# Will this change to a Trainium2 kernel pass its check?

The kernel runs 3 model parts in a row (t5enc, olmod, granited) on the 8 cores of one Trainium2 chip. It is written with Tile and Bass and kept as a source tree under src/, which a build step joins into one file. The check builds it, runs it in the instruction-level simulator with the race detector on, and compares the outputs with a reference. The source before the change passes.

## The change

~~~diff
--- a/src/olmod/plan.py
+++ b/src/olmod/plan.py
@@ -1,4 +1,4 @@
-from src.common.arena import Ring
+from src.common.arena import Ring, Zone
 from src.common.base import BF16, F32, KIB, N_CORES, bytes_of
 from src.common.exchange import Block
 from src.common.memory import ALIGN
@@ -26,6 +26,7 @@
     L.kt_new, L.r_qk = e("kt_new", [NG, GP, SG]), e("r_qk", [2, B], F32)
     L.v_new = spare("v_new", [NG, HD])
     masks(L, a.zone("h", 512))
+    softmax(L, Zone(a, ring[0], ring[2]))
     late_tiles(L, a.zone("f"))
     L.tp, L.ps = a.banks("olmod transposes"), a.banks("olmod")
 def early_rows(L, z):
@@ -52,13 +53,14 @@
     L.perm_f, L.perm = z("perm_f", [NR, NT, GP], F32), z("perm", [NR, NT, GP])
     L.cols = z("cols", [6], F32)
     L.eps = z("eps", [1], F32)
+def softmax(L, z):
+    L.mx, L.shift, L.sums = z("mx", [5], F32), z("shift", [1], F32), z("sums", [5], F32)
+    L.e, L.et = z("e", [NJ1 * 128]), z("et", [NJ1, PAIRS])
+    L.den, L.rden = z("den", [1], F32), z("rden", [PAIRS], F32)
 def late_tiles(L, z):
     sent = lambda name, width, dtype: aligned(L, z, name, [B, width], dtype)
     L.a_mine, L.b_mine = sent("a_mine", NL, BF16), sent("b_mine", ROW, F32)
     L.z_mine, L.d_mine = sent("z_mine", D, BF16), sent("d_mine", ROW, F32)
-    L.mx, L.shift, L.sums = z("mx", [5], F32), z("shift", [1], F32), z("sums", [5], F32)
-    L.e, L.et = z("e", [NJ1 * 128]), z("et", [NJ1, PAIRS])
-    L.den, L.rden = z("den", [1], F32), z("rden", [PAIRS], F32)
     L.mixt = z("mixt", [HL, B])
     L.mt_all, L.x1t = z("mt_all", [DC, B]), z("x1t", [DC, B])
     L.gains = z("gains", [2, NL], parts=B)
--- a/src/olmod/qkv.py
+++ b/src/olmod/qkv.py
@@ -8,7 +8,8 @@
 def transpose_x(L):
     ps = L.tp.tile([128, 1024], BF16, "tp")
     bank = blocks(ps, DC, B), ps[:, : DC * B]
-    transposed(L.nc, L.xt[:].rearrange("p c b -> p (c b)"), every(L.xn, DC), L.const.ident[:B, :B], bank)
+    out = L.xt[:].rearrange("p c b -> p (c b)")
+    transposed(L.nc, out, every(L.xn, DC), L.const.ident[:B, :B], bank, 1)
 def weight(L, n):
     return L.wqkv[n][:].rearrange("p (c n) -> p c n", c=DC)
 def project_qk(L):
--- a/src/schedule.py
+++ b/src/schedule.py
@@ -20,7 +20,7 @@
 """
 FEED_FORWARD = """
     F01 X2 F02 F03 X3 O4 O5 X4 F04 X5 olmod.allocate olmod.load_qkv G1 olmod.rows G2
-    olmod.load_keys:2 D0 G3 olmod.load_keys:4 D1 I0 olmod.x W0 G4 olmod.load_keys:5 olmod.turn_x
+    olmod.load_keys:2 D0 G3 olmod.load_keys:4 D1 I0 olmod.x W0 olmod.turn_x G4 olmod.load_keys:5
     I1 W1 olmod.queries G5 olmod.squares olmod.load_keys:7 olmod.load_values:9 olmod.masks
     olmod.tables olmod.rotation D2 D3 olmod.rotate D4 olmod.new_values D5 olmod.no_keys
     olmod.place_values olmod.load_keys:12 W2 W3 olmod.load_values:12 W4 W5 olmod.load_output
~~~

## Review

The diff moves the softmax tiles from zone "f" into a Zone built from ring[0] and ring[2] in src/olmod/plan.py. Which memory does ring denote there, and what is placed around the masks and late_tiles lines of the old source?

~~~text
$ cat -n src/olmod/plan.py | sed -n '1,75p'
1	from src.common.arena import Ring
2	from src.common.base import BF16, F32, KIB, N_CORES, bytes_of
3	from src.common.exchange import Block
4	from src.common.memory import ALIGN
5	from src.olmod.config import (
6	    B, D, DC, FH, FL, GP, HC, HD, HL, NG, NJ, NJ1, NL, NR, NT, PAIRS, SG,
7	)
8	from src.olmod.rows import ROW
9	W = 8 * KIB
10	GROUP = 4 * KIB
11	KT = NJ * 128 * 2
12	def allocate(L):
13	    a = L.arena
14	    L.v_dram = L.nc.dram_tensor("v_new_rows", [B, NL], BF16)
15	    first, b, c, d, e = (a.zone(z) for z in "abcde")
16	    L.at_w = first.slots(W, 3)
17	    early_rows(L, first)
18	    keys, tail = b.slots(GROUP, 6), c.slots(GROUP, 5)
19	    assert c.next == d.next, "zone d follows c"
20	    L.at_keys = [*keys, d.take(GROUP), *tail]
21	    L.at_values = [*d.slots(GROUP, 9), *e.slots(GROUP, 3)]
22	    L.at_gate_up = [*keys[::2], *L.at_w[1:], tail[0], tail[2], tail[4]]
23	    landings(L, e)
24	    ring, spare = e.slots(KT, 4), a.zone("g")
25	    L.kt_ring = Ring(a.tile, [*ring, *spare.slots(KT, 2)])
26	    L.kt_new, L.r_qk = e("kt_new", [NG, GP, SG]), e("r_qk", [2, B], F32)
27	    L.v_new = spare("v_new", [NG, HD])
28	    masks(L, a.zone("h", 512))
29	    late_tiles(L, a.zone("f"))
30	    L.tp, L.ps = a.banks("olmod transposes"), a.banks("olmod")
31	def early_rows(L, z):
32	    L.xn = z("xn", [D], parts=B)
33	    L.row_b, L.row_g = z("row_b", [6, 128], parts=1), z("row_g", [2, NL], parts=1)
34	    L.rot = z("rot", [128], F32)
35	    L.xt = z("xt", [DC, B])
36	    L.sq = z("sq", [2 * HL, B])
37	    L.ss_mine = z("ss_mine", [2 * B], F32, parts=1)
38	    L.at_vn, L.at_qt = z.next, z.next + 2 * NL
39	    L.qkg, L.qk_rot = z("qkg", [2 * HL, B], F32), z("qk_rot", [2 * HL, B], F32)
40	def aligned(L, z, name, shape, dtype):
41	    return L.arena.tile(name, shape, dtype, z.take(-(-bytes_of(shape[1:], dtype) // ALIGN) * ALIGN))
42	def landings(L, z):
43	    tile = lambda name, width, dtype: aligned(L, z, name, [B, N_CORES, width], dtype)
44	    L.a_all, L.b_all = tile("a_all", NL, BF16), tile("b_all", ROW, F32)
45	    L.z_all, L.d_all = tile("z_all", NL, BF16), tile("d_all", ROW, F32)
46	    every = (L.a_all, L.b_all, L.z_all, L.d_all)
47	    L.block = Block([t[:] for t in every], len(every))
48	def masks(L, z):
49	    L.mask_a = z("mask_a", [NT, GP])
50	    L.qm = z("qm", [NR, NT, 32])
51	    L.mask_b = z("mask_b", [5, GP, SG])
52	    L.perm_f, L.perm = z("perm_f", [NR, NT, GP], F32), z("perm", [NR, NT, GP])
53	    L.cols = z("cols", [6], F32)
54	    L.eps = z("eps", [1], F32)
55	def late_tiles(L, z):
56	    sent = lambda name, width, dtype: aligned(L, z, name, [B, width], dtype)
57	    L.a_mine, L.b_mine = sent("a_mine", NL, BF16), sent("b_mine", ROW, F32)
58	    L.z_mine, L.d_mine = sent("z_mine", D, BF16), sent("d_mine", ROW, F32)
59	    L.mx, L.shift, L.sums = z("mx", [5], F32), z("shift", [1], F32), z("sums", [5], F32)
60	    L.e, L.et = z("e", [NJ1 * 128]), z("et", [NJ1, PAIRS])
61	    L.den, L.rden = z("den", [1], F32), z("rden", [PAIRS], F32)
62	    L.mixt = z("mixt", [HL, B])
63	    L.mt_all, L.x1t = z("mt_all", [DC, B]), z("x1t", [DC, B])
64	    L.gains = z("gains", [2, NL], parts=B)
65	    L.ss_a, L.r_a, L.diag = z("ss_a", [1], F32, B), z("r_a", [1], F32, B), z("diag", [B], parts=B)
66	    L.junk = [z(f"junk{n}", [128], parts=B) for n in range(2)]
67	    L.hid = [z(f"hid{k}", [HC], parts=B) for k in range(2)]
68	    L.hidt = [z(f"hidt{k}", [FH, B]) for k in range(2)]
69	    L.ss_m = z("ss_m", [1], F32, B)
70	def results(L):
71	    tile, at = L.arena.tile, L.at_values
72	    L.x1n = tile("x1n", [B, N_CORES, NL], F32, at[9])
73	    L.res = tile("res", [B, D], BF16, at[11])
74	    L.sg = tile("sg", [B, 2, FL // 2], F32, at[8])
~~~

ring holds slots of KT bytes in zone e, and kt_ring takes the four of them and two of zone g; the softmax zone would span from the first slot to the third. Where across src/ are kt_ring, Ring, Zone, the transposed helper and the tiles being moved used?

~~~text
$ grep -rnE 'kt_ring|\bRing\b|class Zone|Zone\(|def transposed|transposed\(|L\.(mx|shift|sums|e|et|den|rden)\b' src
src/olmod/mlp.py:20:    transposed(L.nc, L.hidt[half][:], [L.hid[half][:, cols] for cols in HIDDEN[half]], L.const.ident[:B, :B], bank, 1 - half)
src/olmod/attn.py:8:    L.kt[g] = kt = L.kt_ring.tile([128, NJ, 128], BF16, "kt")
src/olmod/attn.py:13:        transposed(L.nc, kt[:, j0 : j0 + n, :], keys[j0 : j0 + n], L.const.ident[:], bank, k)
src/olmod/attn.py:29:    minus_max(L.nc, L.shift[:], [ps[:] for ps in L.ps_s], SCALE, L.mx[:])
src/olmod/attn.py:31:        e = L.e[:, 512 * k : 512 * k + (512 if k < 4 else 128)]
src/olmod/attn.py:32:        exps(L.nc, e, ps[:], L.shift[:], SCALE, L.sums[:, k : k + 1])
src/olmod/attn.py:38:        transposed(L.nc, L.et[:, j0:j1, :], blocks(L.e, NJ1)[j0:j1], perm, bank)
src/olmod/attn.py:40:    inverse(L.nc, L.den[:], L.sums[:])
src/olmod/attn.py:42:    column_to_rows(L.nc, ps[:], [L.den[:]], L.perm_f[:].rearrange("p s t i -> p (s t i)"))
src/olmod/attn.py:43:    L.nc.vector.tensor_copy(L.rden[:], ps[:])
src/olmod/attn.py:49:    accumulate(L.nc, L.ps_mix[:, cols], [(v[j], L.et[:, j, cols]) for j in range(NJ1)])
src/olmod/attn.py:52:    times(L.nc, L.mixt[:], by_head(L.ps_mix), by_head(L.rden))
src/olmod/attn.py:55:    transposed(L.nc, L.a_mine[:], [L.mixt[:, h, :] for h in range(HL)], L.const.ident[:], bank)
src/olmod/plan.py:1:from src.common.arena import Ring
src/olmod/plan.py:25:    L.kt_ring = Ring(a.tile, [*ring, *spare.slots(KT, 2)])
src/olmod/plan.py:59:    L.mx, L.shift, L.sums = z("mx", [5], F32), z("shift", [1], F32), z("sums", [5], F32)
src/olmod/plan.py:60:    L.e, L.et = z("e", [NJ1 * 128]), z("et", [NJ1, PAIRS])
src/olmod/plan.py:61:    L.den, L.rden = z("den", [1], F32), z("rden", [PAIRS], F32)
src/olmod/qkv.py:11:    transposed(L.nc, L.xt[:].rearrange("p c b -> p (c b)"), every(L.xn, DC), L.const.ident[:B, :B], bank)
src/olmod/residual.py:15:        transposed(L.nc, L.mt_all[:, here, :], chunks[here], L.const.ident[:B, :B], bank, half)
src/common/evacuate.py:16:def transposed(nc, out, ins, eye, bank, n=0):
src/common/arena.py:17:        return Zone(self, lo + skip, hi)
src/common/arena.py:21:        return Ring(self.bank, BANKS[stage])
src/common/arena.py:24:class Zone:
src/common/arena.py:37:        return Ring(self.arena.tile, self.slots(bytes_of(shape, dtype), n))
src/common/arena.py:38:class Ring:
src/granited/plan.py:1:from src.common.arena import Ring
src/granited/plan.py:14:    L.kt_ring = Ring(L.arena.tile, [g.take(KT), f.take(KT)])
src/granited/plan.py:20:    ring = lambda *places: Ring(L.arena.tile, places)
src/granited/plan.py:56:    spaced = lambda: Ring(L.arena.tile, z.slots(256, 2))
src/granited/steps.py:28:        transposed(L.nc, L.osb[:, :, t], [columns], L.const.ident[:], ([ps[:]], ps[:]), 1 - t)
src/granited/qkv.py:8:    L.kt = L.kt_ring.tile([128, 16, KTW], BF16, "kt")
src/granited/qkv.py:19:            transposed(L.nc, dst[:, :, :, first : first + 4], keys, L.const.ident[:], bank, 1 - half)
src/t5enc/attn.py:33:    transposed(L.nc, exp_t(L, n), blocks(exp_tile(L, n), NT), L.const.ident[:], bank, hh)
src/t5enc/attn.py:51:    transposed(L.nc, L.mixt[i % 2][:], every(L.mixq[i % 2], 2), L.flip[:], (blocks(view, 2), view))
src/t5enc/wo.py:12:    transposed(L.nc, L.xres[:, :, span(i, 3)], columns, L.const.ident[:], bank)
~~~

kt_ring is drawn in src/olmod/attn.py line 8, and mx, shift, sums, e, et, den, rden are used there in lines 29 to 52. In what order are the kt tiles read against the writes of the softmax tiles in src/olmod/attn.py?

~~~text
$ cat -n src/olmod/attn.py | sed -n '1,60p'
1	from src.common.base import BF16, F32
2	from src.common.evacuate import times, transposed
3	from src.common.layout import blocks
4	from src.common.matmul import accumulate, column_to_rows
5	from src.common.softmax import exps, inverse, minus_max
6	from src.olmod.config import B, GP, HD, HL, NG, NJ, NJ1, NR, NT, PAIRS, SCALE
7	def keys_transpose(L, g):
8	    L.kt[g] = kt = L.kt_ring.tile([128, NJ, 128], BF16, "kt")
9	    n, keys = 4 if g == NG - 1 else 8, blocks(L.kc[g], NJ, HD)
10	    for k, j0 in enumerate(range(0, NJ, n)):
11	        ps = L.tp.tile([128, n, 128], BF16, "tp")
12	        bank = [ps[:, j, :] for j in range(n)], ps[:]
13	        transposed(L.nc, kt[:, j0 : j0 + n, :], keys[j0 : j0 + n], L.const.ident[:], bank, k)
14	def open_scores(L):
15	    L.ps_s = [L.ps.tile([128, 512 if k < 4 else 128], F32, "ps_s") for k in range(5)]
16	    a = L.mask_a[:].rearrange("p s i -> p (s i)")
17	    for k, ps in enumerate(L.ps_s):
18	        b = L.mask_b[:, :4] if k < 4 else L.mask_b[:, 4:]
19	        for t in range(NT):
20	            L.nc.tensor.matmul(ps[32 * t : 32 * t + 32, :], a, b, start=True, stop=False)
21	def scores(L, rnd):
22	    last = rnd == NR - 1
23	    for k, ps in enumerate(L.ps_s):
24	        for t in range(NT):
25	            g = NT * rnd + t
26	            cols = L.kt[g][:, 4 * k : 4 * k + 4, :] if k < 4 else L.kt_new[:, g]
27	            L.nc.tensor.matmul(ps[32 * t : 32 * t + 32, :], L.qm[:, rnd, t, :], cols, start=False, stop=last)
28	def softmax(L):
29	    minus_max(L.nc, L.shift[:], [ps[:] for ps in L.ps_s], SCALE, L.mx[:])
30	    for k, ps in enumerate(L.ps_s):
31	        e = L.e[:, 512 * k : 512 * k + (512 if k < 4 else 128)]
32	        exps(L.nc, e, ps[:], L.shift[:], SCALE, L.sums[:, k : k + 1])
33	def transpose_weights(L):
34	    perm = L.perm[:].rearrange("p s t i -> p (s t i)")
35	    for j0, j1 in ((0, 8), (8, NJ1)):
36	        ps = L.tp.tile([128, j1 - j0, PAIRS], BF16, "tp")
37	        bank = [ps[:, j, :] for j in range(j1 - j0)], ps[:]
38	        transposed(L.nc, L.et[:, j0:j1, :], blocks(L.e, NJ1)[j0:j1], perm, bank)
39	def denominators(L):
40	    inverse(L.nc, L.den[:], L.sums[:])
41	    ps = L.ps.tile([128, PAIRS], F32, "ps_den")
42	    column_to_rows(L.nc, ps[:], [L.den[:]], L.perm_f[:].rearrange("p s t i -> p (s t i)"))
43	    L.nc.vector.tensor_copy(L.rden[:], ps[:])
44	def weighted_values(L, g):
45	    if g == 0:
46	        L.ps_mix = L.ps.tile([128, PAIRS], F32, "ps_mix")
47	    cols = slice(g * GP, (g + 1) * GP)
48	    v = [*blocks(L.vc[g], NJ, HD), L.v_new[:, g, :]]
49	    accumulate(L.nc, L.ps_mix[:, cols], [(v[j], L.et[:, j, cols]) for j in range(NJ1)])
50	def mix_to_rows(L):
51	    by_head = lambda t: t[:].rearrange("p (b h) -> p h b", h=HL)
52	    times(L.nc, L.mixt[:], by_head(L.ps_mix), by_head(L.rden))
53	    ps = L.tp.tile([B, HL, HD], BF16, "tp")
54	    bank = [ps[:, h, :] for h in range(HL)], ps[:].rearrange("b h e -> b (h e)")
55	    transposed(L.nc, L.a_mine[:], [L.mixt[:, h, :] for h in range(HL)], L.const.ident[:], bank)
56	    L.ex.gather("a", L.a_all[:], L.a_mine[:])
~~~

Ring, Zone and banks stand in src/common/arena.py at lines 17 to 38. How does Zone place tiles between its two bounds, does it check the upper one, and how does Ring hand out slots?

~~~text
$ cat -n src/common/arena.py | sed -n '1,60p'
1	from concourse import bass
2	from src.common.base import BF16, F32, P, bytes_of
3	from src.common.memory import ALIGN, BANK, BANKS, ZONES
4	class Arena:
5	    def __init__(self, sbuf, psum):
6	        self.sbuf, self.psum = sbuf, psum
7	        self.zones, at = {}, 0
8	        for name, size in ZONES:
9	            assert size % ALIGN == 0 or name == ZONES[-1][0], name
10	            self.zones[name] = (at, at + size)
11	            at += size
12	    def tile(self, name, shape, dtype, at):
13	        align = None if at % ALIGN else ALIGN
14	        return self.sbuf.tile(shape, dtype, name=name, offset=at, align_bytes=align)
15	    def zone(self, name, skip=0):
16	        lo, hi = self.zones[name]
17	        return Zone(self, lo + skip, hi)
18	    def bank(self, name, shape, dtype, n):
19	        return self.psum.tile(shape, dtype, name=name, offset=BANK * n)
20	    def banks(self, stage):
21	        return Ring(self.bank, BANKS[stage])
22	    def fixed(self, stage, columns=BANK // 4):
23	        return [self.bank(f"bank{n}", [P, columns], F32, n) for n in BANKS[stage]]
24	class Zone:
25	    def __init__(self, arena, lo, hi):
26	        self.arena, self.next, self.hi = arena, lo, hi
27	    def take(self, size):
28	        at = self.next
29	        self.next += -(-size // 32) * 32
30	        assert self.next <= self.hi, f"{self.next - self.hi} bytes too many"
31	        return at
32	    def __call__(self, name, shape, dtype=BF16, parts=P):
33	        return self.arena.tile(name, [parts, *shape], dtype, self.take(bytes_of(shape, dtype)))
34	    def slots(self, size, n):
35	        return [self.take(size) for _ in range(n)]
36	    def ring(self, shape, dtype=BF16, n=2):
37	        return Ring(self.arena.tile, self.slots(bytes_of(shape, dtype), n))
38	class Ring:
39	    def __init__(self, make, places):
40	        self.make, self.places, self.turn = make, list(places), 0
41	    def tile(self, shape, dtype, name):
42	        place = self.places[self.turn % len(self.places)]
43	        self.turn += 1
44	        return self.make(name, shape, dtype, place)
45	    def bank(self, name="bank"):
46	        return self.tile([P, BANK // 4], F32, name)
47	def cut(tile, offset, shape, dtype=BF16):
48	    flat = tile[:, offset // 2 : (offset + bytes_of(shape, dtype)) // 2]
49	    if dtype != BF16:
50	        flat = flat.bitcast(dtype)
51	    names = "abcd"[: len(shape)]
52	    if len(shape) == 1:
53	        return flat
54	    return flat.rearrange(f"p ({' '.join(names)}) -> p {' '.join(names)}", **dict(zip(names[1:], shape[1:])))
55	def backwards(ap):
56	    *outer, (step, n) = ap.ap
57	    return bass.AP(ap.tensor, ap.offset + (n - 1) * step, [*outer, [-step, n]])
~~~

Scores read kt before softmax writes e, and Zone.take stops at its upper bound; but allocate makes the softmax tiles before keys_transpose draws kt over them. What do lib/concourse files say of a tile placed at an offset over a live one?

~~~text
$ grep -rnE 'overlap|offset=|align_bytes|def release|released' lib/concourse/tile.py
(library or docs, not printed)
~~~

Arena.tile calls sbuf.tile with an offset. Which class is that sbuf, and what do NJ, NG, PAIRS, ZONES and BANKS hold?

~~~text
$ grep -rnE 'Arena\(|sbuf ?=|tile_pool|^(NJ1?|NG|NR|NT|PAIRS|HD|B|GP|SG)\b|ZONES ?=|BANKS ?=|BANK ?=|ALIGN ?=|\("[a-h]", |"olmod|"t5enc|"granited|def (minus_max|exps|inverse)' src
src/olmod/down.py:53:    L.ex.gather("d", L.d_all[:], L.d_mine[:])
src/olmod/config.py:2:B = 48
src/olmod/config.py:14:PAIRS = B * HL
src/olmod/config.py:15:GP = 8
src/olmod/config.py:16:NG = PAIRS // GP
src/olmod/config.py:17:SG = 128 // GP
src/olmod/config.py:18:NJ = S // SG
src/olmod/config.py:19:NJ1 = NJ + 1
src/olmod/config.py:22:NT = 4
src/olmod/config.py:23:NR = NG // NT
src/olmod/attn.py:56:    L.ex.gather("a", L.a_all[:], L.a_mine[:])
src/olmod/plan.py:28:    masks(L, a.zone("h", 512))
src/olmod/plan.py:30:    L.tp, L.ps = a.banks("olmod transposes"), a.banks("olmod")
src/olmod/plan.py:60:    L.e, L.et = z("e", [NJ1 * 128]), z("et", [NJ1, PAIRS])
src/olmod/loads.py:13:    L.stream.vectors("olmod_rows", moves)
src/olmod/loads.py:17:    L.stream.run("olmod_qkv", [Load(t, src, piece=SHORT, lanes=EARLY) for t, src in zip(L.wqkv, srcs)])
src/olmod/loads.py:25:    L.stream.run(f"olmod_{name}{len(tiles)}", loads)
src/olmod/loads.py:34:    L.stream.run("olmod_wo", [Load(L.wo, by_partition(L.ins["w_o"]), piece=PIECE)])
src/olmod/loads.py:45:    L.stream.run("olmod_gate_up", loads)
src/olmod/loads.py:64:    L.stream.run("olmod_down", loads)
src/olmod/residual.py:21:    L.ex.gather("b", L.b_all[:], L.b_mine[:])
src/main.py:7:SPECS = {"t5enc": T5ENC, "olmod": OLMOD, "granited": GRANITED}
src/main.py:16:        kit = Kit(tc, Arena(sbuf, psum))
src/schedule.py:42:        "t5enc": t5enc.steps(t5),
src/schedule.py:43:        "olmod": olmod.steps(ol) | {"x": lambda: keep_rows(kit.nc, plan.out_rows(t5, OLMOD_ROWS), ol.xn[:])},
src/schedule.py:44:        "granited": granited.steps(gr) | {"x": lambda: granited.take_x(gr, ol.res[0:GRANITED_ROWS, :])},
src/schedule.py:48:    run("t5enc", START)
src/schedule.py:52:        run("t5enc", ATTENTION)
src/schedule.py:53:        t5.ring = arena.banks("t5enc last attention")
src/schedule.py:54:        run("t5enc", LAST_ATTENTION)
src/schedule.py:55:        t5.ring = arena.banks("t5enc ffn")
src/schedule.py:56:        run("t5enc", FEED_FORWARD)
src/schedule.py:58:        run("olmod", OLMOD)
src/schedule.py:60:        run("granited", GRANITED)
src/schedule.py:62:        run("granited", "finish")
src/common/arena.py:9:            assert size % ALIGN == 0 or name == ZONES[-1][0], name
src/common/memory.py:1:ALIGN = 256
src/common/memory.py:2:ZONES = (
src/common/memory.py:4:    ("a", 35584),
src/common/memory.py:5:    ("b", 24576),
(70 lines in all)
~~~

src/main.py line 16 does not yet show how overlapping tiles are ordered. Open hazards: softmax tiles over kt slots, turn_x placed earlier, and the shared transposes bank. What is the step order in src/schedule.py around turn_x, keys and softmax?

~~~text
$ cat -n src/schedule.py | sed -n '1,64p'
1	from src.common.handover import keep_rows
2	from src.common.order import see_all
3	from src.common.script import Runner
4	from src.granited import steps as granited
5	from src.granited.config import B as GRANITED_ROWS
6	from src.olmod import steps as olmod
7	from src.olmod.config import B as OLMOD_ROWS
8	from src.t5enc import plan
9	from src.t5enc import steps as t5enc
10	START = """
11	    B6 T0 U0 B1 T1 U1 B1 K0 T2 R0 K1 E0 R1 U2 E1 T3 K2 R2 E2 U3 T4 K3 R3 U4 E3 T5 K4 R4 K5 E4 U5
12	    R5 E5 Q0 V0
13	"""
14	ATTENTION = """
15	    S0 Q2 S1 Q1 P0 V5 S2 V1 P1 V4 S3 V3 P2 S4 V2 P3 S5 A0 Q3 A1 N0 P4 M0 A2 P5 S6 Q4 S7 A3 N1
16	    Q5 P6 M1 S8 A4 Y0 P7 A5 S9 N2 O0 P8 A6 X0 S10 H1 A7 M2 N3 P9 S11 O1
17	"""
18	LAST_ATTENTION = """
19	    A8 M3 A9 N4 P10 Y3 P11 X1 M4 A10 A11 F00 N5 O2 O3 M5
20	"""
21	FEED_FORWARD = """
22	    F01 X2 F02 F03 X3 O4 O5 X4 F04 X5 olmod.allocate olmod.load_qkv G1 olmod.rows G2
23	    olmod.load_keys:2 D0 G3 olmod.load_keys:4 D1 I0 olmod.x W0 G4 olmod.load_keys:5 olmod.turn_x
24	    I1 W1 olmod.queries G5 olmod.squares olmod.load_keys:7 olmod.load_values:9 olmod.masks
25	    olmod.tables olmod.rotation D2 D3 olmod.rotate D4 olmod.new_values D5 olmod.no_keys
26	    olmod.place_values olmod.load_keys:12 W2 W3 olmod.load_values:12 W4 W5 olmod.load_output
27	"""
28	OLMOD = """
29	    keys load_gate_up values load_down granited.allocate mix granited.vectors
30	    granited.load_early granited.constants output granited.own_gains granited.rope residual hidden down settle sum
31	    result
32	"""
33	GRANITED = """
34	    x load:0 tables first_x keys:0,0,1,2 project:0 attend:0 out:0
35	    load:1 mlp:0 tables keys:1,0 down:0 next:1 keys:1,1,2,3 project:1 attend:1 out:1
36	    load:2 mlp:1 tables keys:2,0 down:1 next:2 keys:2,1,2,3 project:2 attend:2 out:2
37	    mlp:2 down:2
38	"""
39	def program(kit, t5, ol, gr):
40	    ex, arena = kit.ex, kit.arena
41	    run = Runner({
42	        "t5enc": t5enc.steps(t5),
43	        "olmod": olmod.steps(ol) | {"x": lambda: keep_rows(kit.nc, plan.out_rows(t5, OLMOD_ROWS), ol.xn[:])},
44	        "granited": granited.steps(gr) | {"x": lambda: granited.take_x(gr, ol.res[0:GRANITED_ROWS, :])},
45	    })
46	    t5enc.open_layer(t5)
47	    ol.ss_all = plan.next_landing(t5, 2 * OLMOD_ROWS)
48	    run("t5enc", START)
49	    t5enc.late_constants(t5)
50	    with ex.block(plan.block(t5)):
51	        plan.attention_banks(t5)
52	        run("t5enc", ATTENTION)
53	        t5.ring = arena.banks("t5enc last attention")
54	        run("t5enc", LAST_ATTENTION)
55	        t5.ring = arena.banks("t5enc ffn")
56	        run("t5enc", FEED_FORWARD)
57	    with ex.block(ol.block):
58	        run("olmod", OLMOD)
59	    with ex.block(gr.block):
60	        run("granited", GRANITED)
61	        see_all(kit.tc, kit.nc.sync, kit.stream.log, ex.log)
62	        run("granited", "finish")
~~~

Schedule lines 22 to 27 put olmod.allocate before the t5enc steps G1 to W5, and turn_x would move ahead of G4 and load_keys:5; keys and softmax come later in OLMOD. Which t5enc tiles lie in the zones that xt, kt and the softmax tiles take, per the plan module that line 8 imports?

~~~text
$ cat -n src/t5enc/plan.py | sed -n '8,80p'
8	MIX_O = 0
9	HID_O = (24 * KIB, 34 * KIB, 0, 10 * KIB)
10	XYRAW_O = 44 * KIB
11	LAND = 48 * KIB
12	SN_O = 0
13	PB_O = SN_O + N_SN * T * 4
14	PT_O = PB_O + N_PB * T * 2
15	OUT_O = 0
16	JUNK_O = PT_O
17	SCRATCH = PT_O + N_PT * T * 2
18	def allocate(L):
19	    a = L.arena
20	    e, f = a.zone("e"), a.zone("f")
21	    L.land, L.scratch = e("land", [LAND // 2]), f("scratch", [SCRATCH // 2])
22	    L.w_qkv = [cut(L.land, o, [KT_D, DC]) for o in (WQ_O, WK_O, WV_O)]
23	    L.xt, L.xyraw = cut(L.land, XT_O, [KT_D, T]), cut(L.land, XYRAW_O, [2, T])
24	    L.junk = cut(L.scratch, JUNK_O, [D])
25	    x, xy = a.zone("b"), a.zone("b")
26	    L.x = [x(f"x{i}", [D]) for i in range(NT)]
27	    L.xy = [xy(f"xy{i}", [16 * P]) for i in range(NT)]
28	    weights, down = a.zone("d"), a.zone("c")
29	    L.w_g, L.w_u = weights("w_g", [KT_D, FC]), weights("w_u", [KT_D, FC])
30	    L.w_d = down("w_d", [8 * NF, DC])
31	    attention(L, a.zone("a"))
32	    strips, ffn = a.zone("g"), a.zone("g")
33	    L.bias = [strips(f"bias{h}", [STRIP]) for h in range(HEADS)]
34	    feed_forward(L, ffn, a.zone("h"))
35	def attention(L, z):
36	    L.w_o = z("w_o", [KT_D, DC])
37	    L.qt, L.kt = z("qt", [2, T]), z("kt", [2, T])
38	    L.rb = z("rb", [T], F32)
39	    L.xs, L.xres = z("xs", [NT, DC]), z("xres", [2, T])
40	    L.mixq = [z(f"mixq{n}", [DC]) for n in range(2)]
41	    L.mixt = [z(f"mixt{n}", [2 * P]) for n in range(2)]
42	    L.xyp = [z(f"xyp{n}", [2 * P]) for n in range(N_XY)]
43	    L.sq = [z(f"sq{n}", [2 * P]) for n in range(N_XY)]
44	    L.ssqcol = [z(f"ssqcol{n}", [32]) for n in range(2)]
45	    L.ssqrow = [z(f"ssqrow{n}", [32 * len(group)]) for n, group in enumerate(SSQ_GROUPS)]
46	    L.v = z("v", [NT, HEADS, DH + 1])
47	    L.flip = z("flip", [P])
48	    L.g_a, L.g_af, L.g_m = z("g_a", [KT_D]), z("g_af", [KT_D], F32), z("g_m", [2])
49	    L.ssx, L.rstd, L.split = z("ssx", [NT], F32), z("rstd", [NT], F32), z("split", [2 * NT])
50	    L.nmax = z("nmax", [2 * 2 * NT], F32)
51	    L.rinv = z("rinv", [NT, HEADS], F32)
52	    L.mhalf = z("mhalf", [1], F32)
53	def feed_forward(L, z, sums):
54	    L.outp = [z(f"outp{n}", [2, DC]) for n in range(2)]
55	    L.hid = [z(f"hid{n}", [NF * P]) for n in range(3)]
56	    L.gu = [z(f"gu{n}", [2 * P]) for n in range(3)]
57	    L.gl = [z(f"gl{n}", [P]) for n in range(3)]
58	    L.rb2 = [z(f"rb2_{n}", [P], F32) for n in range(2)]
59	    L.sst = [z(f"sst{n}", [8 * 32]) for n in range(2)]
60	    L.ssq2, L.rstd2, L.split2 = z("ssq2", [8 * NT], F32), z("rstd2", [NT], F32), z("split2", [2 * NT])
61	    L.ssq = [sums(f"ssq_in{n}", [8 * 32 * len(group)]) for n, group in enumerate(SSQ_GROUPS)]
62	    L.colf, L.rowf = sums("colf", [32], F32), sums("rowf", [32], F32)
63	def attention_banks(L):
64	    a = L.arena
65	    L.pt_bank, (L.o_bank,), L.s = a.fixed("t5enc exps"), a.fixed("t5enc products"), a.fixed("t5enc scores", 1024)
66	    L.ring = a.banks("t5enc attention")
67	def block(L):
68	    free = [L.land[:, 0 : XT_O // 2], L.scratch[:, SCRATCH // 2 - 16 :]]
69	    outs = NT - N_HID + N_HID // 2
70	    return Block([*free, *(t[:] for t in (*L.xy, *L.ssq))], 3 * NT + outs + len(SSQ_GROUPS) + 1)
71	def next_landing(L, n):
72	    return cut(L.ssq[0], 0, [n], F32)[0:N_CORES]
73	def mix_view(L, i):
74	    return cut(L.land, MIX_O + 4 * KIB * i, [8, 2 * P])
75	def xy_view(L, i):
76	    return L.xy[i][:].rearrange("p (r c) -> p r c", r=8)
77	def hid_view(L, i):
78	    return cut(L.land, HID_O[i % N_HID], [8, NF * P])
79	def out_view(L, i):
80	    return cut(L.scratch, OUT_O + 4 * KIB * i, [8, DC])
~~~

The t5enc plan puts attention tiles in zone a, where olmod early_rows puts xt, and scratch in zone f, where late_tiles shift down. Open: zone a tiles that G4 still reads, and early writers of shifted tiles. Which lines use those t5enc tiles, the gains tile and the sizes deciding xt's offset?

~~~text
$ grep -rnE 'L\.(mhalf|g_m|flip|rinv|nmax|split|rstd|ssx|g_af|g_a)\b|L\.gains|L\.xt\b.*B|^(N_XY|HEADS|DH|NT|T|DC|KT_D|SSQ_GROUPS|D|HL|NL|S|KIB|N_SN|N_PB|N_PT) =' src
src/olmod/down.py:41:    packed = [L.d_mine, L.gains, *L.junk, *tiles]
src/olmod/config.py:3:D = 2048
src/olmod/config.py:4:DC = D // 128
src/olmod/config.py:6:S = 256
src/olmod/config.py:7:NL = HL * HD
src/olmod/config.py:22:NT = 4
src/olmod/rows.py:15:    return times(L.nc, mine[:].bitcast(BF16)[:, cols], ps[n], L.gains[:, k, cols])
src/olmod/consts.py:11:    L.nc.vector.tensor_copy(L.gains[:], ps[:])
src/olmod/plan.py:35:    L.xt = z("xt", [DC, B])
src/olmod/plan.py:64:    L.gains = z("gains", [2, NL], parts=B)
src/olmod/qkv.py:11:    transposed(L.nc, L.xt[:].rearrange("p c b -> p (c b)"), every(L.xn, DC), L.const.ident[:B, :B], bank)
src/common/base.py:5:KIB = 1024
src/granited/config.py:4:D = 2048
src/granited/consts.py:19:    L.nc.vector.tensor_scalar(L.half_gains[:], L.gains[:], 0.5, None, op0=ALU.mult)
src/granited/plan.py:36:    L.gains, L.half_gains = z("gains", [2, LAYERS, 2]), z("half_gains", [2, LAYERS, 2], F32)
src/granited/loads.py:53:    moves += [(L.gain0, L.gain0[:], gain0), (L.gains, L.gains[:, 1], L.ins["g_m"].rearrange(split, t=2))]
src/granited/loads.py:57:    L.stream.own(L.gains[:, 0], own.rearrange("l (q t) -> q l t", t=2))
src/granited/residual.py:21:    times(L.nc, halves(L.gx), halves(L.x), gain(L.gains, L.sent).unsqueeze(2).to_broadcast([128, 2, B]))
src/t5enc/stats.py:7:    by_pow(L.nc, rstd, ssq, RMS_EPS, D, L.mhalf[:, 0:1])
src/t5enc/config.py:3:NT = T // P
src/t5enc/config.py:5:DC = D // N_CORES
src/t5enc/config.py:7:KT_D = D // P
src/t5enc/config.py:14:N_XY = 3
src/t5enc/config.py:16:SSQ_GROUPS = ((0,), (1,), (2, 3), (4, 5))
src/t5enc/attn.py:25:        nmax = L.nmax[:, n : n + 1]
src/t5enc/attn.py:45:    rinv = L.rinv[:, i, :].unsqueeze(2)
src/t5enc/attn.py:51:    transposed(L.nc, L.mixt[i % 2][:], every(L.mixq[i % 2], 2), L.flip[:], (blocks(view, 2), view))
src/t5enc/plan.py:47:    L.flip = z("flip", [P])
src/t5enc/plan.py:48:    L.g_a, L.g_af, L.g_m = z("g_a", [KT_D]), z("g_af", [KT_D], F32), z("g_m", [2])
src/t5enc/plan.py:49:    L.ssx, L.rstd, L.split = z("ssx", [NT], F32), z("rstd", [NT], F32), z("split", [2 * NT])
src/t5enc/plan.py:50:    L.nmax = z("nmax", [2 * 2 * NT], F32)
src/t5enc/plan.py:51:    L.rinv = z("rinv", [NT, HEADS], F32)
src/t5enc/plan.py:52:    L.mhalf = z("mhalf", [1], F32)
src/t5enc/steps.py:17:    nc.gpsimd.memset(L.mhalf[:], -0.5)
src/t5enc/steps.py:22:    nc.vector.tensor_copy(L.g_af[:], L.g_a[:])
src/t5enc/steps.py:27:    reversal(L.nc, L.flip[:])
src/t5enc/steps.py:45:        "R": lambda i: stats.row_broadcast(L, L.split[:, 2 * i : 2 * i + 2], L.rb[:, span(i, 1)]),
src/t5enc/loads.py:14:    s.vectors("t5_gain", [(L.g_a, L.g_a[:].rearrange("p (h j) -> p h j", j=HALF), gains)])
src/t5enc/loads.py:25:        s.run("t5_bias", [*strips, Load(L.g_m, ins["g_m"][:].rearrange("(m p) -> p m", p=P))])
src/t5enc/wo.py:24:        scaled(L.nc, pay[:, span(m, 1)], xy[:, m, :], L.g_m[:, m : m + 1])
(45 lines in all)
~~~

t5enc/stats.py line 7 reads mhalf, the last tile of the zone a attention list, and down.py line 41 lists d_mine, gains and junk. Open: what computes that power, and what it hands to the feed-forward.

~~~text
$ cat -n src/t5enc/stats.py | sed -n '1,50p'
1	from src.common.base import ALU, P
2	from src.common.matmul import column_to_rows
3	from src.common.norms import by_pow, two_summands
4	from src.t5enc.config import D, RMS_EPS
5	from src.t5enc.plan import ssq_view
6	def rstd_of(L, ssq, rstd, split=None):
7	    by_pow(L.nc, rstd, ssq, RMS_EPS, D, L.mhalf[:, 0:1])
8	    if split is not None:
9	        two_summands(L.nc.gpsimd, split[:, 0:1], split[:, 1:2], rstd)
10	def row_broadcast(L, split, out_row):
11	    bank = L.ring.bank()
12	    column_to_rows(L.nc, bank[:, 0:P], [split[:, n : n + 1] for n in range(2)], L.const.ident[:])
13	    L.nc.vector.tensor_copy(out_row, bank[:, 0:P])
14	def rows_of(L, col, out_rows):
15	    L.nc.vector.transpose(L.rowf[:], col[:])
16	    for q in range(4):
17	        L.nc.gpsimd.partition_broadcast(
18	            out_rows[:, 32 * q : 32 * q + 32], L.rowf[32 * q : 32 * q + 1, :], channels=P
19	        )
20	def ffn_columns(L, i):
21	    L.nc.vector.transpose(L.sst[i % 2][:].rearrange("p (r c) -> p r c", r=8), ssq_view(L, i))
22	def ffn_stats(L, i):
23	    part, n = L.sst[i % 2][:].rearrange("p (r c) -> p c r", r=8)[:, 0, :], 8
24	    while n > 1:
25	        n //= 2
26	        total = L.ssq2[:, 8 * i + n : 8 * i + 2 * n]
27	        L.nc.gpsimd.tensor_tensor(total, part[:, 0:n], part[:, n : 2 * n], ALU.add)
28	        part = total
29	    if i < 2:
30	        rstd_of(L, part, L.rstd2[:, i : i + 1], L.split2[:, 2 * i : 2 * i + 2])
31	    else:
32	        rstd_of(L, part, L.colf[:, 0:1])
33	def ffn_row(L, i):
34	    row_broadcast(L, L.split2[:, 2 * i : 2 * i + 2], L.rb2[i % 2][:])
35	def ffn_row_on_pool(L, i):
36	    rows_of(L, L.colf, L.rb2[i % 2])
~~~

ffn_stats in stats.py reads mhalf through rstd_of at lines 30 and 32, after which split2 or colf feeds the rows. Open: which schedule step calls ffn_stats for which index, before or after the new place of turn_x.

~~~text
$ cat -n src/t5enc/steps.py | sed -n '36,115p'
36	        elif i == 1:
37	            qkv.first_k(L, first, KT_D // 2, KT_D)
38	            evacs.extend(lambda n=n, bank=bank: qkv.scale_qk(L, 1, n, bank) for n, bank in enumerate(first))
39	        else:
40	            evacs.append(qkv.project_qk(L, 1, i))
41	    return {
42	        "B": lambda n: idle(L.nc, L.ring.bank(), L.const.zeros, n),
43	        "T": lambda i: qkv.transpose_x(L, i),
44	        "U": lambda i: qkv.row_stats(L, i),
45	        "R": lambda i: stats.row_broadcast(L, L.split[:, 2 * i : 2 * i + 2], L.rb[:, span(i, 1)]),
46	        "K": project_k,
47	        "E": lambda i: evacs.pop(0)(),
48	        "Q": lambda i: qkv.project_qk(L, 0, i)(),
49	        "V": lambda b: qkv.project_v(L, b)(),
50	    }
51	def attention_steps(L):
52	    def unit(u):
53	        attn.scores(L, u)
54	        attn.softmax(L, u)
55	    def transposes(u):
56	        attn.transpose_p(L, u, 0)
57	        attn.transpose_p(L, u, 1)
58	    def arrive_mix(i, hold=False):
59	        L.ex.arrive(("mix", i), [plan.mix_view(L, i)], hold)
60	    def mix(i):
61	        attn.transpose_mix(L, i)
62	        L.ex.send(("mix", i), plan.mix_view(L, i), L.mixt[i % 2][:])
63	        if i != 1:
64	            arrive_mix(i)
65	    return {
66	        "S": unit,
67	        "P": transposes,
68	        "A": lambda u: attn.attend(L, u),
69	        "N": lambda i: attn.normalize(L, i),
70	        "M": mix,
71	        "H": lambda i: arrive_mix(i, hold=True),
72	        "Y": lambda i: wo.residual_t(L, i),
73	        "V": lambda b: qkv.project_v(L, b)(),
74	        "Q": lambda i: qkv.project_qk(L, 0, i)(),
75	        "O": lambda i: wo.project_o(L, i),
76	        "X": lambda i: wo.send_xy(L, i),
77	    }
78	def feed_forward_steps(L):
79	    later = [lambda: None]
80	    def up(i, j):
81	        if j == 0:
82	            stats.ffn_columns(L, 0)
83	            stats.ffn_stats(L, 0)
84	        activate, gate = ffn.ffn_up(L, i, j)
85	        if j == 0:
86	            stats.ffn_row(L, 0)
87	        later.pop()()
88	        activate()
89	        later.append(gate)
90	        if j == 2:
91	            stats.ffn_columns(L, 1)
92	            stats.ffn_stats(L, 1)
93	        if j == NF - 1:
94	            later.pop()()
95	            ffn.send_hid(L, i)
96	    def unit(i):
97	        if i == 1:
98	            stats.ffn_row(L, i)
99	        ffn.ffn_unit(L, i)
100	        if i + 1 < NT:
101	            stats.ffn_stats(L, i + 1)
102	        if i == 2:
103	            L.ex.arrive(("xy", NT - 1), [L.xy[NT - 1][:]], hold=True)
104	        ffn.send_hid(L, i)
105	        if i + 1 < NT:
106	            stats.ffn_row_on_pool(L, i + 1)
107	    def project(i):
108	        down.down(L, i)
109	        down.send_out(L, i)
110	    return {
111	        "F": lambda ij: up(*divmod(ij, 10)),
112	        "G": unit,
113	        "D": project,
114	        "I": lambda i: down.arrive_out(L, i),
115	        "W": lambda i: down.store_out(L, i),
~~~

Lines 95 to 101 show that G4 runs ffn_stats(5), which reads mhalf, so the moved turn_x writes xt before that read, while G5 has no such read. Open: what lib/concourse does when a tile is read after an overlapping tile was written.

~~~text
$ grep -rnE 'another tensor|other tensor|overwritten|clobber|stale|uninitiali[sz]ed|unwritten|[Oo]wner of|overlapping (tile|alloc|tensor)|use.after.(free|release)' lib/concourse
(library or docs, not printed)
~~~

The grep did not settle how Tile treats an overlapping tile read late. The mhalf hazard weighs most, and the overlap rests partly on sizes not printed. Does the check stop on a cycle between the xt write and the mhalf read in G4?

## Verdict

1. The change places the softmax tiles over the first two kt slots, shifts later zone f tiles down, moves turn_x before G4 and passes 1 to transposed.
2. Softmax: attn.py lines 23 to 32 read kt in scores and then ps_s in softmax; the data order likely protects kt. Zone.take bounds the size (arena.py line 30). How Tile treats tiles allocated before kt but used after it was not read, so this stays open.
3. The shifted zone f tiles lie over t5enc scratch; their first writers were not all read. This stays open and is weighed lower. The shared transposes bank and the engine chosen by the 1 are open too.
4. xt is in zone a (olmod/plan.py line 35), as is mhalf, last in t5enc/plan.py line 52. With the likely sizes T=768, four heads of 64 and NL=256, xt covers bytes 31744 to 33280 of the zone and mhalf starts at 32992.
5. G4 calls ffn_stats(5) (steps.py lines 100 and 101), which reads mhalf (stats.py lines 7 and 32). G5 skips it. The old order put turn_x after G4, hence after that last read.
6. Now the xt write comes first. Tile likely makes it wait for the release of mhalf, while G4, with that last read, likely stands behind the write on in-order engines: a cycle. If Tile does not hold the slot, a bad read follows instead; deadlock weighs more.

Forecast: deadlock.

## The check

~~~text
tile_stack_t5enc_olmod_granited.py: 50 modules, 2206 lines
E   concourse.bass_interp.DeadlockException: Deadlock detected!
E   Tile k_past4_3085 (needed by I-8240, InstRemoteWaitInc from src/common/stream.py:26) is waiting for a slot of tag 'offset=54528 bytes=4096 bufs=1 align_bytes=256' of pool 'sbuf' (bufs=1); all of that tag's slots are held by xy4_119.
E   Tile bank_2868 (needed by I-8221, InstRemoteWaitInc from src/t5enc/ffn.py:41) is waiting for a slot of tag 'offset=10240 bytes=2048 bufs=1 align_bytes=32' of pool 'psum' (bufs=1); all of that tag's slots are held by tp_2849.
E   Tile xt_1951 (needed by I-2866, InstTensorCopy from src/common/evacuate.py:19) is waiting for a slot of tag 'offset=34304 bytes=1536 bufs=1 align_bytes=256' of pool 'sbuf' (bufs=1); live tiles on the bytes of that tag's free slots: mhalf_156.
E   If the tiles on a line above must be live at the same time, raise bufs= for their tag or give some of them another tag.
E   If tiles on the same bytes must be live at the same time, give one of them other bytes, for example with offset= or a larger ring window.
Core 0 deadlocked waiting for tile slot k_past4_3085 (space=SB, bytes=524288, tag=Some("offset=54528 bytes=4096 bufs=1 align_bytes=256_sbuf_95")) in I-8240
Core 0 deadlocked waiting for tile slot bank_2868 (space=PSUM, bytes=262144, tag=Some("offset=10240 bytes=2048 bufs=1 align_bytes=32_psum_98")) in I-8221
Core 0 deadlocked waiting for tile slot xt_1951 (space=SB, bytes=196608, tag=Some("offset=34304 bytes=1536 bufs=1 align_bytes=256_sbuf_95")) in I-2866
(cores stuck: [0]; every core's waits and its program are in check.log)
1 failed
~~~

## Finding the cause

The check stopped on the slot cycle: xt_1951 at offset 34304, 1536 bytes, waits for live mhalf_156; the other two waits name xy4 and a tp bank. With turn_x kept early, mhalf or xt can be given other bytes, as the message advises. Who writes sq, ss_mine, qkg and qk_rot, which follow xt in zone a, and who else opens that zone?

~~~text
$ grep -rnE 'L\.(sq|ss_mine|qkg|qk_rot|at_vn|at_qt|mhalf)\b|zone\("a|in "abcde"' src
src/olmod/plan.py:15:    first, b, c, d, e = (a.zone(z) for z in "abcde")
src/olmod/plan.py:37:    L.sq = z("sq", [2 * HL, B])
src/olmod/plan.py:38:    L.ss_mine = z("ss_mine", [2 * B], F32, parts=1)
src/olmod/plan.py:39:    L.at_vn, L.at_qt = z.next, z.next + 2 * NL
src/olmod/plan.py:40:    L.qkg, L.qk_rot = z("qkg", [2 * HL, B], F32), z("qk_rot", [2 * HL, B], F32)
src/olmod/steps.py:55:    L.ex.settle(L.ss_mine, L.a_mine, L.b_mine, L.z_mine)
src/olmod/qkv.py:22:    squares(L.nc, L.sq[:], L.ps_qk[:])
src/olmod/qkv.py:25:    row_sums(L.nc, ps_ss[:], L.const.ones[:, 0:1], [L.sq[:, h::HL, :] for h in range(HL)])
src/olmod/qkv.py:26:    L.nc.vector.tensor_copy(L.ss_mine[:], ps_ss[:].rearrange("o t b -> o (t b)"))
src/olmod/qkv.py:27:    L.ex.gather("ss", L.ss_all, L.ss_mine[:], ONE_ROW)
src/olmod/qkv.py:29:    times(L.nc, L.qkg[:], L.ps_qk[:], L.gqk.unsqueeze(2).to_broadcast([128, 2 * HL, B]))
src/olmod/qkv.py:31:    L.nc.tensor.matmul(ps[:], L.rot[:], L.qkg[:], start=True, stop=True)
src/olmod/qkv.py:32:    L.nc.scalar.copy(L.qk_rot[:], ps[:])
src/olmod/qkv.py:35:    L.vn = L.arena.tile("vn", [B, NL], BF16, L.at_vn)
src/olmod/qkv.py:50:    L.qt = L.arena.tile("qt", [HD, B, HL], BF16, L.at_qt)
src/olmod/qkv.py:55:    times(nc, L.qt[:], L.qk_rot[:, 0:HL, :].rearrange("p h b -> p b h"), per_head[0])
src/olmod/qkv.py:60:    times(nc, new, L.qk_rot[:, HL : 2 * HL, :].rearrange("p h b -> p b h"), per_head[1])
src/granited/plan.py:68:    L.gx, L.sq = z("gx", [64], F32), z("sq", [64])
src/granited/residual.py:41:    times(nc, L.sq[:], x[:], x[:])
src/granited/residual.py:43:    row_sums(nc, ps[0:1, 0:B], L.const.ones[:, 0:1], blocks(L.sq, 2, B))
src/t5enc/stats.py:7:    by_pow(L.nc, rstd, ssq, RMS_EPS, D, L.mhalf[:, 0:1])
src/t5enc/plan.py:31:    attention(L, a.zone("a"))
src/t5enc/plan.py:43:    L.sq = [z(f"sq{n}", [2 * P]) for n in range(N_XY)]
src/t5enc/plan.py:52:    L.mhalf = z("mhalf", [1], F32)
src/t5enc/steps.py:17:    nc.gpsimd.memset(L.mhalf[:], -0.5)
src/t5enc/wo.py:25:    squares(L.nc, L.sq[i % N_XY][:].rearrange("p (m t) -> p m t", m=2), xy)
src/t5enc/wo.py:31:    sq = L.sq[i % N_XY]
~~~

src/olmod/qkv.py writes sq at line 22, ss_mine at 26, qkg at 29 and qk_rot at 32, and src/t5enc/plan.py line 31 is the one t5enc line printed here that opens zone a. In which functions do these writes stand?

~~~text
$ cat -n src/olmod/qkv.py | sed -n '1,62p'
1	from src.common.base import BF16, F32, N_CORES
2	from src.common.evacuate import times, transposed
3	from src.common.exchange import ONE_ROW
4	from src.common.layout import blocks, every
5	from src.common.matmul import accumulate, side_by_side
6	from src.common.norms import by_exp, row_sums, squares
7	from src.olmod.config import B, D, DC, GP, HD, HL, NG, NL, NR, NT, SG
8	def transpose_x(L):
9	    ps = L.tp.tile([128, 1024], BF16, "tp")
10	    bank = blocks(ps, DC, B), ps[:, : DC * B]
11	    out = L.xt[:].rearrange("p c b -> p (c b)")
12	    transposed(L.nc, out, every(L.xn, DC), L.const.ident[:B, :B], bank, 1)
13	def weight(L, n):
14	    return L.wqkv[n][:].rearrange("p (c n) -> p c n", c=DC)
15	def project_qk(L):
16	    L.ps_qk = L.ps.tile([128, 2 * HL, B], F32, "ps_qk")
17	    for t in range(2):
18	        w = weight(L, t)
19	        for h in range(HL):
20	            pairs = [(w[:, c, h * HD : (h + 1) * HD], L.xt[:, c, :]) for c in range(DC)]
21	            accumulate(L.nc, L.ps_qk[:, HL * t + h, :], pairs)
22	    squares(L.nc, L.sq[:], L.ps_qk[:])
23	def send_squares(L):
24	    ps_ss = L.ps.tile([1, 2, B], F32, "ps_ss")
25	    row_sums(L.nc, ps_ss[:], L.const.ones[:, 0:1], [L.sq[:, h::HL, :] for h in range(HL)])
26	    L.nc.vector.tensor_copy(L.ss_mine[:], ps_ss[:].rearrange("o t b -> o (t b)"))
27	    L.ex.gather("ss", L.ss_all, L.ss_mine[:], ONE_ROW)
28	def rotate_qk(L):
29	    times(L.nc, L.qkg[:], L.ps_qk[:], L.gqk.unsqueeze(2).to_broadcast([128, 2 * HL, B]))
30	    ps = L.tp.tile([128, 2 * HL, B], F32, "ps_rot")
31	    L.nc.tensor.matmul(ps[:], L.rot[:], L.qkg[:], start=True, stop=True)
32	    L.nc.scalar.copy(L.qk_rot[:], ps[:])
33	def project_v(L):
34	    nc, wv = L.nc, weight(L, 2)
35	    L.vn = L.arena.tile("vn", [B, NL], BF16, L.at_vn)
36	    ps_v = L.tp.tile([128, NL], F32, "ps_v")
37	    halves = [(slice(64 * n, 64 * n + B), slice(HD * n, HD * (n + 1))) for n in range(HL)]
38	    side_by_side(
39	        nc, [ps_v[rows, cols] for rows, cols in halves], lambda c, n: (L.xt[:, c, :], wv[:, c, halves[n][1]]), range(DC)
40	    )
41	    for rows, cols in halves:
42	        nc.scalar.copy(L.vn[:, cols], ps_v[rows, cols])
43	def place_v(L):
44	    nc = L.nc
45	    nc.gpsimd.dma_start(out=L.v_dram[:, :], in_=L.vn[:])
46	    src = L.v_dram.rearrange("b n -> (b n)").rearrange("(g i e) -> i g e", g=NG, i=GP)
47	    nc.gpsimd.dma_start(out=L.v_new[0:128:SG, :, :], in_=src)
48	def finish_qk(L):
49	    nc, r = L.nc, L.r_qk
50	    L.qt = L.arena.tile("qt", [HD, B, HL], BF16, L.at_qt)
51	    ps_t = L.tp.tile([128, 2, B], F32, "ps_t")
52	    row_sums(nc, ps_t[:].rearrange("p t b -> p (t b)"), L.const.ones_f[:N_CORES, :], [L.ss_all])
53	    by_exp(nc, r[:], ps_t[:], L.eps[:], D)
54	    per_head = [r[:, t, :].unsqueeze(2).to_broadcast([128, B, HL]) for t in range(2)]
55	    times(nc, L.qt[:], L.qk_rot[:, 0:HL, :].rearrange("p h b -> p b h"), per_head[0])
56	    q = L.qt[:].rearrange("p b h -> p (b h)").rearrange("p (s t i) -> p s t i", s=NR, t=NT)
57	    for s in range(NR):
58	        nc.vector.tensor_copy(L.qm[:, s, :, GP * s : GP * (s + 1)], q[:, s])
59	    new = L.kt_new[:].rearrange("p g i s -> p (g i) s")[:, :, 0].rearrange("p (b h) -> p b h", h=HL)
60	    times(nc, new, L.qk_rot[:, HL : 2 * HL, :].rearrange("p h b -> p b h"), per_head[1])
~~~

qkv.py lines 22 and 32 put the sq and qk_rot writes in project_qk and rotate_qk; which steps call these the lines did not show, but ps_qk needs xt, and schedule lines 24 and 25 likely run them as queries and rotate after G4. Does moving mhalf to the last 32 bytes of zone a free xt's bytes and let the check pass?

The message names xt_1951, offset 34304 and 1536 bytes, waiting while mhalf_156 is live. t5enc/plan.py line 52 places mhalf last in the zone a attention list, on bytes that olmod/plan.py line 35 gives to xt. The step G4 runs ffn_stats(5) (t5enc/steps.py lines 100 and 101), and rstd_of reads mhalf at t5enc/stats.py line 7. The changed schedule line puts olmod.turn_x before G4, so the copy into xt from evacuate.py line 19 waits for a release that G4 brings, while G4 needs bank_2868, whose slot tp_2849 holds until that copy has read it. k_past4 waits on xy4, which is likely a consequence. The moved turn_x set it off.

~~~diff
--- a/src/t5enc/plan.py
+++ b/src/t5enc/plan.py
@@ -49,7 +49,7 @@
     L.ssx, L.rstd, L.split = z("ssx", [NT], F32), z("rstd", [NT], F32), z("split", [2 * NT])
     L.nmax = z("nmax", [2 * 2 * NT], F32)
     L.rinv = z("rinv", [NT, HEADS], F32)
-    L.mhalf = z("mhalf", [1], F32)
+    L.mhalf = L.arena.tile("mhalf", [P, 1], F32, z.hi - 32)
 def feed_forward(L, z, sums):
     L.outp = [z(f"outp{n}", [2, DC]) for n in range(2)]
     L.hid = [z(f"hid{n}", [NF * P]) for n in range(3)]
~~~

The build likely finds no cycle, since mhalf then lies behind xt at the end of zone a, on bytes of qk_rot that are likely written after G4. The check likely passes with turn_x still early; the softmax tiles over the kt slots remain the main open risk.

~~~text
tile_stack_t5enc_olmod_granited.py: 50 modules, 2206 lines
Relative error of output 0 in the simulator: 4.385e-03
Relative error of output 1 in the simulator: 6.640e-03
Relative error of output 2 in the simulator: 7.488e-03
1 passed
~~~

## Why

The changed src/schedule.py puts olmod.turn_x, which writes xt, ahead of G4, whose ffn_stats(5) reads mhalf through rstd_of in src/t5enc/stats.py. The scheduler's report at the build has the copy into xt_1951 waiting while mhalf_156 is live on its bytes, and bank_2868, needed from src/t5enc/ffn.py:41, waiting for a slot held by tp_2849. That tp_2849 is turn_x's bank and bank_2868 one of G4's, which would close the cycle, fits the numbers (2849, I-2866, 2868) but is not printed. Moving mhalf alone to the end of zone a made the check pass; whether the softmax placement or the argument 1 contributed to the deadlock was not isolated. With xt and mhalf on shared bytes, turn_x after G4 held and turn_x before G4 failed; with separate bytes, turn_x before G4 held.

Read before the verdict: src/olmod/plan.py:1-75, src/olmod/attn.py:1-60, src/common/arena.py:1-60, src/schedule.py:1-64, src/t5enc/plan.py:8-80, src/t5enc/stats.py:1-50, src/t5enc/steps.py:36-115.
